# Will this change to a Trainium2 kernel pass its check?

The kernel runs 3 model parts in a row (falcon3, mt5d, qwen306) on the 8 cores of one Trainium2 chip. It is written with Tile and Bass and kept as a source tree under src/, which a build step joins into one file. The check builds it, runs it in the instruction-level simulator with the race detector on, and compares the outputs with a reference. The source before the change passes.

## The change

~~~diff
--- a/src/common/softmax.py
+++ b/src/common/softmax.py
@@ -4,9 +4,9 @@
     if other is None:
         return k.V.up(k.dve.tensor_scalar(m, m, -scale, None, ALU.mult))
     return k.V.up(k.dve.tensor_scalar(m, m, other, -scale, ALU.max, ALU.mult))
-def exps(k, out, rows, m, scale, total, after):
+def exps(k, out, rows, m, scale, after, total=None):
     k.A.wait(after)
-    return k.A.up(k.act.activation(out, rows, ACT.Exp, bias=m, scale=scale, accum_out=total))
+    return k.A.up(k.act.activation(out, rows, ACT.Exp, bias=m, scale=scale, **({} if total is None else {"accum_out": total})))
 def inverse(k, total, after, other=None):
     k.V.wait(after)
     if other is not None:
--- a/src/mt5d/attention.py
+++ b/src/mt5d/attention.py
@@ -1,8 +1,9 @@
 from src.common import softmax
 from src.common.arena import BF16
-from src.common.kernel import ALU, X
+from src.common.kernel import ACT, ALU, X
 from src.mt5d import qkv
-from src.mt5d.config import GROUPS, KEYS, SCALE
+from src.mt5d.config import GROUPS, HALVES, KEYS, SCALE
+HALF_BANKS = ((3, 7), (4, 6))
 def masked(k):
     c = k.c
     for g in range(2):
@@ -20,10 +21,10 @@
 def exps(k, g, full):
     p = k.m
     rows = k.bank[3 + g][:, 0:KEYS[g]]
-    m, r = p.small[:, g:g + 1], p.small[:, 3 + g:4 + g]
+    m = p.small[:, g:g + 1]
     k.V.wait(full)
     ready = softmax.shift(k, m, SCALE, k.V.up(k.dve.reduce_max(m, rows, X)))
-    return softmax.exps(k, p.p[g][:], rows, m, SCALE, r, ready)
+    return softmax.exps(k, p.p[g][:], rows, m, SCALE, ready)
 def turned(k, p, pT, banks, rows):
     keys, tiles, marks = p.shape[1], pT.shape[1], []
     k.P.wait(rows)
@@ -36,20 +37,17 @@
         line.wait(k.P.up(full))
         marks.append(line.up(copy(pT[0:n, lo:hi, :], b[0:n, 0:128 * (hi - lo)].rearrange("p (t n) -> p t n", n=128))))
     return marks
-def spread(k, g, inverses, bank, after):
-    k.P.wait(after)
-    for head, token, n, row in GROUPS[g]:
-        mm = softmax.spread(k, k.bank[bank][64 * head:64 * head + 64, token:token + n], inverses, slice(row, row + n))
-    return k.P.up(mm)
-def weighed(k, g, v, pT, keys, bank, turns):
+def weighed(k, g, v, pT, keys, turns):
+    c, tiles, marks = k.c, range(-(-keys // 128)), []
     k.P.wait(*turns)
-    tiles = range(-(-keys // 128))
-    for head, token, n, row in GROUPS[g]:
-        for t in tiles:
-            at = slice(0, min(128, keys - 128 * t))
-            mm = k.pe.matmul(k.bank[bank][64 * head:64 * head + 64, token:token + n], v[at, t, 64 * head:64 * head + 64],
-                             pT[at, t, row:row + n], start=t == 0, stop=t == tiles[-1], skip_group_check=True)
-    return k.P.up(mm)
+    for bank, lhsT in zip(HALF_BANKS[g // 2], (lambda at, t, head: c.ones[at, 0:64], lambda at, t, head: v[at, t, 64 * head:64 * head + 64])):
+        for head, token, n, row in GROUPS[g]:
+            for t in tiles:
+                at = slice(0, min(128, keys - 128 * t))
+                mm = k.pe.matmul(k.bank[bank][64 * head:64 * head + 64, token:token + n], lhsT(at, t, head), pT[at, t, row:row + n],
+                                 start=t == 0, stop=t == tiles[-1], skip_group_check=True)
+        marks.append(k.P.up(mm))
+    return marks
 def run(k):
     p = k.m
     qkv.run(k)
@@ -57,22 +55,20 @@
     full = [scores(k, g) for g in range(3)]
     done = [exps(k, g, full[g]) for g in range(3)]
     qkv.turn_v(k)
-    turns = []
-    for g in range(3):
-        r = p.small[:, 3 + g:4 + g]
-        inverse = softmax.inverse(k, r, done[g])
-        banks = [(g, 0, k.V, k.dve.tensor_copy)] + [(3 + g, 1, k.A, k.act.copy)] * (g == 2)
-        turns.append(turned(k, p.p[g], p.pT[g], banks, done[g]))
-        total = spread(k, g, r, 3, inverse)
+    turns = [turned(k, p.p[g], p.pT[g], [(g, 0, k.V, k.dve.tensor_copy)] + [(3 + g, 1, k.A, k.act.copy)] * (g == 2), done[g]) for g in range(3)]
     k.P.wait(p.v_in)
-    for g in range(3):
-        mm = weighed(k, g, p.v, p.pT[g], KEYS[g], 7, turns[g])
-    divided(k, mm, total)
-def divided(k, full, total):
+    marks = [weighed(k, g, p.v, p.pT[g], KEYS[g], turns[g]) for g in range(3)]
+    for t in range(2):
+        divided(k, t, *marks[t + 1])
+def divided(k, t, sums, full):
     p = k.m
-    k.A.wait(total)
-    k.V.wait(k.A.up(k.act.copy(p.inv[:], k.bank[3][:, 0:192])), full)
-    p.mix_in = k.V.up(k.dve.tensor_tensor(p.mix[:], k.bank[7][:, 0:192], p.inv[:], ALU.mult))
+    lo, n = HALVES[t]
+    total, mix = (k.bank[i][:, lo:lo + n] for i in HALF_BANKS[t])
+    inv = p.inv[:, lo:lo + n]
+    k.A.wait(sums)
+    k.A.wait(k.A.up(k.act.activation(inv, total, ACT.Ln)))
+    k.V.wait(k.A.up(k.act.activation(inv, inv, ACT.Exp, scale=-1.0)), full)
+    p.mix_in = k.V.up(k.dve.tensor_tensor(p.mix[:, lo:lo + n], mix, inv, ALU.mult))
 def send(k, n):
     k.x.gather(k.m.mix_all[n][:], k.m.mix[:], "R p f -> S p R f")
 
--- a/src/mt5d/cross.py
+++ b/src/mt5d/cross.py
@@ -19,26 +19,23 @@
     k.A.wait(x_in)
     return x_in, k.A.up(k.act.copy(p.h[:, at, tokens], x))
 def squares(k, i, x_in):
-    x = k.m.x[(slice(None), *part(i))]
-    k.G.wait(x_in)
-    return k.G.up(k.pool.tensor_tensor(k.m.sq[(slice(None), *part(i))], x, x, ALU.mult))
+    p, at = k.m, (slice(None), *part(i))
+    k.A.wait(x_in)
+    return k.A.up(k.act.activation(p.sq[at], p.x[at], ACT.Square))
 def q(k, t, bank, tiles):
     p = k.m
     lo, n = HALVES[t]
     for j in tiles:
         mm = k.pe.matmul(bank[:, 0:n], p.wcq[:, j, :], p.h[:, j, lo:lo + n], start=j == 0, stop=j == 5)
     return mm
-def factors(k, t, bank, after):
+def sums(k, t, bank, after):
     p = k.m
     lo, n = HALVES[t]
-    r, minus = (p.small[:, i + t:i + t + 1] for i in (R, MINUS))
     k.P.wait(*after)
     for row in range(0, 128, n):
         for j in range(6):
             mm = k.pe.matmul(bank[row:row + n, 0:1], p.sq[:, j, lo:lo + n], k.c.ones[:, 0:1], start=j == 0, stop=j == 5)
-    read, ready = norms.power(k, r, bank[:, 0:1], DIM, k.P.up(mm))
-    k.G.wait(ready)
-    return read, k.G.up(k.pool.tensor_scalar(minus, r, -1.0, None, ALU.mult))
+    return k.P.up(mm)
 def scores(k, g):
     p = k.m
     for head, token, n, row in GROUPS[g]:
@@ -46,58 +43,63 @@
         for bank, lo, hi in ((g, 0, 512), (3 + g, 512, 640)):
             mm = k.pe.matmul(k.bank[bank][row:row + n, 0:hi - lo], p.qk[half, 0, token:token + n], p.ck[half, lo:hi], start=True, stop=True)
     return k.P.up(mm)
-def maxima(k, g, full, ready):
+def maxima(k, g, full, factor):
     p = k.m
-    m, m2, minus = (p.small[:, i:i + 1] for i in (g, 3 + g, MINUS + g // 2))
+    m, m2, r, minus = (p.small[:, i:i + 1] for i in (g, 3 + g, R + g // 2, MINUS + g // 2))
     k.V.wait(full)
     k.dve.reduce_max(m, k.bank[g][:], X)
-    k.V.wait(k.V.up(k.dve.reduce_max(m2, k.bank[3 + g][:, 0:128], X)), ready)
+    last = k.V.up(k.dve.reduce_max(m2, k.bank[3 + g][:, 0:128], X))
+    if g != 1:
+        k.V.wait(factor)
+        last = k.V.up(k.dve.tensor_scalar(minus, r, -1.0, None, ALU.mult))
+    k.V.wait(last)
     return k.V.up(k.dve.scalar_tensor_tensor(m, m, m2, minus, ALU.max, ALU.mult))
 def exps(k, g, ready):
     p = k.m
-    m, r, r2, scale = (p.small[:, i:i + 1] for i in (g, 6 + g, 9 + g, R + g // 2))
-    softmax.exps(k, p.cp[g][:, 0:512], k.bank[g][:], m, scale, r, ready)
-    return softmax.exps(k, p.cp[g][:, 512:640], k.bank[3 + g][:, 0:128], m, scale, r2, ready)
+    m, scale = (p.small[:, i:i + 1] for i in (g, R + g // 2))
+    softmax.exps(k, p.cp[g][:, 0:512], k.bank[g][:], m, scale, ready)
+    return softmax.exps(k, p.cp[g][:, 512:640], k.bank[3 + g][:, 0:128], m, scale, ready)
 def run(k):
     p = k.m
     mix, w = p.mix_all[0], p.wo
     k.P.wait(*p.w_in["wo"], *p.w_in["wcq"])
     full = [k.P.up(out.product(k, out.side_by_side(k.bank[u], 144, 2 * u), w, mix, (2 * u, 2 * u + 1), 0, 144)) for u in range(3)]
-    marks = [stream(k, u, full[u]) for u in range(3)]
-    sq = [squares(k, u, marks[u][0]) for u in range(3)]
-    side = out.side_by_side(k.bank[7], 48)
+    side, marks, sq = out.side_by_side(k.bank[7], 48), [], []
+    for u in range(3):
+        marks.append(stream(k, u, full[u]))
+        if u < 2:
+            sq.append(squares(k, u, marks[u][0]))
     k.P.wait(marks[1][1])
     q(k, 0, k.bank[6], range(4))
     out.product(k, side, w, mix, (0, 1, 2), 144, 48)
     k.P.wait(marks[2][1])
     q_in = k.P.up(q(k, 0, k.bank[6], (4, 5)))
     full = k.P.up(out.product(k, side, w, mix, (3, 4, 5), 144, 48, first=False))
+    sq.append(squares(k, 2, marks[2][0]))
     k.A.wait(q_in)
     q_in = k.A.up(k.act.activation(p.qk[:, 0, 0:128], k.bank[6][:, 0:128], ACT.Copy, scale=SCALE))
+    factor = norms.rsqrt(k, p.small[:, R:R + 1], k.bank[5][:, 0:1], DIM, sums(k, 0, k.bank[5], sq))
     x_in, h_in = stream(k, 3, full)
+    late = squares(k, 3, x_in)
     k.P.wait(q_in)
-    first = scores(k, 0)
-    read, factor = factors(k, 0, k.bank[5], sq)
-    ready = [maxima(k, 0, first, factor)]
+    ready = [maxima(k, 0, scores(k, 0), factor)]
     second = scores(k, 1)
     k.P.wait(h_in)
     q_in = k.P.up(q(k, 1, k.bank[7], range(6)))
     k.V.wait(q_in)
     q_in = k.V.up(k.dve.tensor_scalar(p.qk[:, 0, 128:192], k.bank[7][:, 0:64], SCALE, None, ALU.mult))
     ready.append(maxima(k, 1, second, factor))
-    read, factor = factors(k, 1, k.bank[5], [squares(k, 3, x_in), read])
+    read, factor = norms.power(k, p.small[:, R + 1:R + 2], k.bank[5][:, 0:1], DIM, sums(k, 1, k.bank[5], [late, factor]))
     k.P.wait(q_in, read)
     ready.append(maxima(k, 2, scores(k, 2), factor))
     done = [exps(k, g, ready[g]) for g in range(3)]
-    turns = []
-    for g in range(3):
-        r, r2 = (p.small[:, i + g:i + g + 1] for i in (6, 9))
-        inverse = softmax.inverse(k, r, done[g], r2)
-        banks = [(g, 0, k.V, k.dve.tensor_copy)] + [(3 + g, 2, k.A, k.act.copy)] * (g == 2)
-        turns.append(attention.turned(k, p.cp[g], p.cpT[g], banks, done[g]))
-        total = attention.spread(k, g, r, 3, inverse)
+    turn = lambda g: attention.turned(k, p.cp[g], p.cpT[g], [(g, 0, k.V, k.dve.tensor_copy)] + [(3 + g, 2, k.A, k.act.copy)] * (g == 2), done[g])
+    weigh = lambda g: attention.weighed(k, g, p.cv, p.cpT[g], 640, turns[g])
+    turns = [turn(0), turn(1)]
     k.P.wait(*p.cv_in)
-    for g in range(3):
-        mm = attention.weighed(k, g, p.cv, p.cpT[g], 640, 7, turns[g])
-    attention.divided(k, mm, total)
+    marks = [weigh(0)]
+    turns.append(turn(2))
+    marks += [weigh(1), weigh(2)]
+    for t in range(2):
+        attention.divided(k, t, *marks[t + 1])
 
--- a/src/qwen306/attention.py
+++ b/src/qwen306/attention.py
@@ -22,8 +22,8 @@
     k.dve.reduce_max(m2, p.s2[:], X)
     k.V.wait(full)
     ready = softmax.shift(k, m, SCALE, k.V.up(k.dve.reduce_max(m, b[:], X)), m2)
-    softmax.exps(k, p.p[:, 0:512], b[:], m, SCALE, r, ready)
-    done = softmax.exps(k, p.p[:, 512:528], p.s2[:], m, SCALE, r2, ready)
+    softmax.exps(k, p.p[:, 0:512], b[:], m, SCALE, ready, r)
+    done = softmax.exps(k, p.p[:, 512:528], p.s2[:], m, SCALE, ready, r2)
     p.p_in, p.inverse = done, softmax.inverse(k, r, done, r2)
 def turned(k, A, B, C):
     p, c, r = k.q, k.c, k.q.small[:, 2:3]
~~~

## Review

The change reworks the mt5d attention and cross-attention normalisation. What does src/mt5d/attention.py hold before the change, and which banks, tiles and waits does it use?

~~~text
$ cat -n src/mt5d/attention.py | sed -n '1,80p'
1	from src.common import softmax
2	from src.common.arena import BF16
3	from src.common.kernel import ALU, X
4	from src.mt5d import qkv
5	from src.mt5d.config import GROUPS, KEYS, SCALE
6	def masked(k):
7	    c = k.c
8	    for g in range(2):
9	        k.pe.matmul(k.bank[3 + g][:, 0:128], c.ident[:], c.causal[:], start=True, stop=True)
10	    for rows in (slice(64), slice(64, 128)):
11	        k.pe.matmul(k.bank[5][rows, 128:192], c.ident[rows, rows], c.causal[rows, rows], start=True, stop=True)
12	def scores(k, g):
13	    p, n = k.m, KEYS[g]
14	    b = k.bank[3 + g]
15	    k.P.wait(p.qk_in)
16	    for head, token, rows, row in GROUPS[g]:
17	        half = slice(64 * head, 64 * head + 64)
18	        mm = k.pe.matmul(b[row:row + rows, 0:n], p.qk[half, 0, token:token + rows], p.qk[half, 1, 0:n], start=False, stop=True, skip_group_check=True)
19	    return k.P.up(mm)
20	def exps(k, g, full):
21	    p = k.m
22	    rows = k.bank[3 + g][:, 0:KEYS[g]]
23	    m, r = p.small[:, g:g + 1], p.small[:, 3 + g:4 + g]
24	    k.V.wait(full)
25	    ready = softmax.shift(k, m, SCALE, k.V.up(k.dve.reduce_max(m, rows, X)))
26	    return softmax.exps(k, p.p[g][:], rows, m, SCALE, r, ready)
27	def turned(k, p, pT, banks, rows):
28	    keys, tiles, marks = p.shape[1], pT.shape[1], []
29	    k.P.wait(rows)
30	    for i, (bank, lo, line, copy) in enumerate(banks):
31	        hi = banks[i + 1][1] if i + 1 < len(banks) else tiles
32	        n = min(128, keys - 128 * lo)
33	        b = k.bank[bank].bitcast(BF16)
34	        for t in range(lo, hi):
35	            full = k.pe.transpose(b[0:n, 128 * (t - lo):128 * (t - lo) + 128], p[:, 128 * t:128 * t + n], k.c.ident[:])
36	        line.wait(k.P.up(full))
37	        marks.append(line.up(copy(pT[0:n, lo:hi, :], b[0:n, 0:128 * (hi - lo)].rearrange("p (t n) -> p t n", n=128))))
38	    return marks
39	def spread(k, g, inverses, bank, after):
40	    k.P.wait(after)
41	    for head, token, n, row in GROUPS[g]:
42	        mm = softmax.spread(k, k.bank[bank][64 * head:64 * head + 64, token:token + n], inverses, slice(row, row + n))
43	    return k.P.up(mm)
44	def weighed(k, g, v, pT, keys, bank, turns):
45	    k.P.wait(*turns)
46	    tiles = range(-(-keys // 128))
47	    for head, token, n, row in GROUPS[g]:
48	        for t in tiles:
49	            at = slice(0, min(128, keys - 128 * t))
50	            mm = k.pe.matmul(k.bank[bank][64 * head:64 * head + 64, token:token + n], v[at, t, 64 * head:64 * head + 64],
51	                             pT[at, t, row:row + n], start=t == 0, stop=t == tiles[-1], skip_group_check=True)
52	    return k.P.up(mm)
53	def run(k):
54	    p = k.m
55	    qkv.run(k)
56	    masked(k)
57	    full = [scores(k, g) for g in range(3)]
58	    done = [exps(k, g, full[g]) for g in range(3)]
59	    qkv.turn_v(k)
60	    turns = []
61	    for g in range(3):
62	        r = p.small[:, 3 + g:4 + g]
63	        inverse = softmax.inverse(k, r, done[g])
64	        banks = [(g, 0, k.V, k.dve.tensor_copy)] + [(3 + g, 1, k.A, k.act.copy)] * (g == 2)
65	        turns.append(turned(k, p.p[g], p.pT[g], banks, done[g]))
66	        total = spread(k, g, r, 3, inverse)
67	    k.P.wait(p.v_in)
68	    for g in range(3):
69	        mm = weighed(k, g, p.v, p.pT[g], KEYS[g], 7, turns[g])
70	    divided(k, mm, total)
71	def divided(k, full, total):
72	    p = k.m
73	    k.A.wait(total)
74	    k.V.wait(k.A.up(k.act.copy(p.inv[:], k.bank[3][:, 0:192])), full)
75	    p.mix_in = k.V.up(k.dve.tensor_tensor(p.mix[:], k.bank[7][:, 0:192], p.inv[:], ALU.mult))
76	def send(k, n):
77	    k.x.gather(k.m.mix_all[n][:], k.m.mix[:], "R p f -> S p R f")
~~~

The file shows bank 3 for inverses, bank 7 for weighted values, banks 3 to 5 for scores, banks 0 to 2 and 5 for transposes. What are GROUPS, HALVES and KEYS in the config?

~~~text
$ cat -n src/mt5d/config.py | sed -n '1,60p'
1	DIM = 768
2	TILES = 6
3	OWN = 24
4	TOKENS = 192
5	ACTIVE = 6
6	SCALE = 0.125
7	HALVES = ((0, 128), (128, 64))
8	GROUPS = (((0, 0, 128, 0),), ((1, 0, 128, 0),), ((0, 128, 64, 0), (1, 128, 64, 64)))
9	KEYS = (128, 128, 192)
~~~

How does src/mt5d/cross.py order its matmuls, squares and factors before the change?

~~~text
$ cat -n src/mt5d/cross.py | sed -n '1,80p'
1	from src.common import norms, softmax
2	from src.common.kernel import ACT, ALU, X
3	from src.mt5d import attention, out
4	from src.mt5d.config import DIM, GROUPS, HALVES, SCALE
5	PARTS = (((0, 1), 0, 6), ((2, 3), 0, 6), ((4, 5), 0, 6), (tuple(range(6)), 6, 2))
6	R, MINUS = 12, 14
7	def part(i):
8	    tiles, core, n = PARTS[i]
9	    return slice(tiles[0], tiles[-1] + 1), slice(24 * core, 24 * core + 24 * n)
10	def stream(k, i, full):
11	    p = k.m
12	    tiles, core, n = PARTS[i]
13	    at, tokens = part(i)
14	    bank = k.bank[(0, 1, 2, 7)[i]][:, 0:24 * n * len(tiles)]
15	    x = p.x[:, at, tokens]
16	    y0 = p.y0_all[:, core:core + n, :].rearrange("p r (i n) -> p i r n", i=6)[:, at]
17	    k.V.wait(full)
18	    x_in = k.V.up(k.dve.tensor_tensor(x.rearrange("p i (r n) -> p i r n", n=24), bank.rearrange("p (i r n) -> p i r n", r=n, n=24), y0, ALU.add))
19	    k.A.wait(x_in)
20	    return x_in, k.A.up(k.act.copy(p.h[:, at, tokens], x))
21	def squares(k, i, x_in):
22	    x = k.m.x[(slice(None), *part(i))]
23	    k.G.wait(x_in)
24	    return k.G.up(k.pool.tensor_tensor(k.m.sq[(slice(None), *part(i))], x, x, ALU.mult))
25	def q(k, t, bank, tiles):
26	    p = k.m
27	    lo, n = HALVES[t]
28	    for j in tiles:
29	        mm = k.pe.matmul(bank[:, 0:n], p.wcq[:, j, :], p.h[:, j, lo:lo + n], start=j == 0, stop=j == 5)
30	    return mm
31	def factors(k, t, bank, after):
32	    p = k.m
33	    lo, n = HALVES[t]
34	    r, minus = (p.small[:, i + t:i + t + 1] for i in (R, MINUS))
35	    k.P.wait(*after)
36	    for row in range(0, 128, n):
37	        for j in range(6):
38	            mm = k.pe.matmul(bank[row:row + n, 0:1], p.sq[:, j, lo:lo + n], k.c.ones[:, 0:1], start=j == 0, stop=j == 5)
39	    read, ready = norms.power(k, r, bank[:, 0:1], DIM, k.P.up(mm))
40	    k.G.wait(ready)
41	    return read, k.G.up(k.pool.tensor_scalar(minus, r, -1.0, None, ALU.mult))
42	def scores(k, g):
43	    p = k.m
44	    for head, token, n, row in GROUPS[g]:
45	        half = slice(64 * head, 64 * head + 64)
46	        for bank, lo, hi in ((g, 0, 512), (3 + g, 512, 640)):
47	            mm = k.pe.matmul(k.bank[bank][row:row + n, 0:hi - lo], p.qk[half, 0, token:token + n], p.ck[half, lo:hi], start=True, stop=True)
48	    return k.P.up(mm)
49	def maxima(k, g, full, ready):
50	    p = k.m
51	    m, m2, minus = (p.small[:, i:i + 1] for i in (g, 3 + g, MINUS + g // 2))
52	    k.V.wait(full)
53	    k.dve.reduce_max(m, k.bank[g][:], X)
54	    k.V.wait(k.V.up(k.dve.reduce_max(m2, k.bank[3 + g][:, 0:128], X)), ready)
55	    return k.V.up(k.dve.scalar_tensor_tensor(m, m, m2, minus, ALU.max, ALU.mult))
56	def exps(k, g, ready):
57	    p = k.m
58	    m, r, r2, scale = (p.small[:, i:i + 1] for i in (g, 6 + g, 9 + g, R + g // 2))
59	    softmax.exps(k, p.cp[g][:, 0:512], k.bank[g][:], m, scale, r, ready)
60	    return softmax.exps(k, p.cp[g][:, 512:640], k.bank[3 + g][:, 0:128], m, scale, r2, ready)
61	def run(k):
62	    p = k.m
63	    mix, w = p.mix_all[0], p.wo
64	    k.P.wait(*p.w_in["wo"], *p.w_in["wcq"])
65	    full = [k.P.up(out.product(k, out.side_by_side(k.bank[u], 144, 2 * u), w, mix, (2 * u, 2 * u + 1), 0, 144)) for u in range(3)]
66	    marks = [stream(k, u, full[u]) for u in range(3)]
67	    sq = [squares(k, u, marks[u][0]) for u in range(3)]
68	    side = out.side_by_side(k.bank[7], 48)
69	    k.P.wait(marks[1][1])
70	    q(k, 0, k.bank[6], range(4))
71	    out.product(k, side, w, mix, (0, 1, 2), 144, 48)
72	    k.P.wait(marks[2][1])
73	    q_in = k.P.up(q(k, 0, k.bank[6], (4, 5)))
74	    full = k.P.up(out.product(k, side, w, mix, (3, 4, 5), 144, 48, first=False))
75	    k.A.wait(q_in)
76	    q_in = k.A.up(k.act.activation(p.qk[:, 0, 0:128], k.bank[6][:, 0:128], ACT.Copy, scale=SCALE))
77	    x_in, h_in = stream(k, 3, full)
78	    k.P.wait(q_in)
79	    first = scores(k, 0)
80	    read, factor = factors(k, 0, k.bank[5], sq)
~~~

The groups are now known: tokens 0 to 127 of head 0 and 1, and tokens 128 to 191 of both in group 2. The hazards are reuse of banks 3, 4, 6, 7; an inverse under Ln; the ones tile; the order on ScalarE; and bank 5. What does the rest of cross.py do?

~~~text
$ cat -n src/mt5d/cross.py | sed -n '76,110p'
76	    q_in = k.A.up(k.act.activation(p.qk[:, 0, 0:128], k.bank[6][:, 0:128], ACT.Copy, scale=SCALE))
77	    x_in, h_in = stream(k, 3, full)
78	    k.P.wait(q_in)
79	    first = scores(k, 0)
80	    read, factor = factors(k, 0, k.bank[5], sq)
81	    ready = [maxima(k, 0, first, factor)]
82	    second = scores(k, 1)
83	    k.P.wait(h_in)
84	    q_in = k.P.up(q(k, 1, k.bank[7], range(6)))
85	    k.V.wait(q_in)
86	    q_in = k.V.up(k.dve.tensor_scalar(p.qk[:, 0, 128:192], k.bank[7][:, 0:64], SCALE, None, ALU.mult))
87	    ready.append(maxima(k, 1, second, factor))
88	    read, factor = factors(k, 1, k.bank[5], [squares(k, 3, x_in), read])
89	    k.P.wait(q_in, read)
90	    ready.append(maxima(k, 2, scores(k, 2), factor))
91	    done = [exps(k, g, ready[g]) for g in range(3)]
92	    turns = []
93	    for g in range(3):
94	        r, r2 = (p.small[:, i + g:i + g + 1] for i in (6, 9))
95	        inverse = softmax.inverse(k, r, done[g], r2)
96	        banks = [(g, 0, k.V, k.dve.tensor_copy)] + [(3 + g, 2, k.A, k.act.copy)] * (g == 2)
97	        turns.append(attention.turned(k, p.cp[g], p.cpT[g], banks, done[g]))
98	        total = attention.spread(k, g, r, 3, inverse)
99	    k.P.wait(*p.cv_in)
100	    for g in range(3):
101	        mm = attention.weighed(k, g, p.cv, p.cpT[g], 640, 7, turns[g])
102	    attention.divided(k, mm, total)
~~~

The lines so far call norms.power with a bank argument. The change calls norms.rsqrt. Does src/common/norms.py define rsqrt, with what arguments, engine and return value?

~~~text
$ cat -n src/common/norms.py | sed -n '1,60p'
1	from src.common.consts import EPS
2	from src.common.kernel import ACT, ALU
3	def rsqrt(k, out, total, dim, after):
4	    k.A.wait(after)
5	    k.A.wait(k.A.up(k.act.activation(out, total, ACT.Ln, bias=k.c.eps[0:out.shape[0], :], scale=1.0 / dim)))
6	    return k.A.up(k.act.activation(out, out, ACT.Exp, scale=-0.5))
7	def power(k, out, total, dim, after):
8	    k.V.wait(after)
9	    read = k.V.up(k.dve.tensor_scalar(out, total, 1.0 / dim, EPS, ALU.mult, ALU.add))
10	    k.G.wait(read)
11	    return read, k.G.up(k.pool.tensor_tensor(out, out, k.c.power[0:out.shape[0], 0:out.shape[1]], ALU.pow))
12	def across(k, out, col, diag, bank, t, after):
13	    c = k.c
14	    k.V.wait(after)
15	    d = k.V.up(k.dve.tensor_scalar(diag[:, t, :], c.ident_f[:], col, None, ALU.mult))
16	    k.P.wait(d)
17	    mm = k.P.up(k.pe.matmul(bank[:, 0:128], c.ones_f[:], diag[:, t, :], start=True, stop=True))
18	    k.A.wait(mm)
19	    return k.A.up(k.act.copy(out, bank[:, 0:128]))
20	class Columns:
21	    def __init__(self, k, tiles, tokens, dim, sq, factor):
22	        self.k, self.tiles, self.tokens, self.dim = k, tiles, tokens, dim
23	        self.sq, self.factor, self.read = sq, factor, None
24	    def begin(self, x, gain, after, out):
25	        k = self.k
26	        r = self.tiles // 2
27	        k.V.wait(after)
28	        wide = k.c.col(gain).unsqueeze(3).to_broadcast([128, r, 2, self.tokens])
29	        split = "p (r m) n -> p r m n"
30	        self.ready = k.V.up(k.dve.tensor_tensor(out[:].rearrange(split, m=2), x.rearrange(split, m=2), wide, ALU.mult))
31	        self.square(x, after)
32	    def square(self, x, after):
33	        k = self.k
34	        k.A.wait(after, self.read)
35	        self.squares = k.A.up(k.act.activation(self.sq[:], x, ACT.Square))
36	    def sums(self, bank, column=None):
37	        k, n = self.k, self.tokens
38	        k.P.wait(self.squares)
39	        for i in range(self.tiles):
40	            mm = k.pe.matmul(bank[:, 0:n], k.c.ones[:], self.sq[:, i, :], start=i == 0, stop=i == self.tiles - 1)
41	        if column is not None:
42	            for i in range(self.tiles):
43	                mm = k.pe.matmul(bank[0:n, 64:65], self.sq[:, i, :], k.c.ones[:, 0:1], start=False, stop=i == self.tiles - 1, skip_group_check=True)
44	        self.read = k.P.up(mm)
45	        return self.read
46	    def factors(self, bank, column=None):
47	        k, n = self.k, self.tokens
48	        mark = self.sums(bank, column)
49	        done = rsqrt(k, self.factor[:], bank[:, 0:n], self.dim, mark)
50	        if column is not None:
51	            done = rsqrt(k, column, bank[0:n, 64:65], self.dim, mark)
52	        return done
~~~

The attention code waits and signals through k.P, k.V, k.A and k.G. What are they in src/common/kernel.py, and where do wait and up come from?

~~~text
$ cat -n src/common/kernel.py | sed -n '1,80p'
1	import concourse.bass as bass
2	from concourse import mybir
3	from src.common.arena import BF16, Arena
4	from src.common.lines import Engine, Line
5	from src.common.stream import Batch, Stream
6	ACT = mybir.ActivationFunctionType
7	ALU = mybir.AluOpType
8	X = mybir.AxisListType.X
9	ds = bass.ds
10	class Kernel:
11	    def __init__(self, tc, ins, outs):
12	        self.tc, self.nc, self.ins, self.outs = tc, tc.nc, ins, outs
13	        self.counters, self.section = [], None
14	        nc = tc.nc
15	        self.P, self.A, self.V, self.G, self.S = (Line(self, e, n) for e, n in (
16	            (nc.tensor, "pe"), (nc.scalar, "act"), (nc.vector, "dve"), (nc.gpsimd, "pool"), (nc.sync, "sp")))
17	        self.pe, self.act, self.dve, self.pool = (Engine(line) for line in (self.P, self.A, self.V, self.G))
18	        self.sp = nc.sync
19	        self.arena = Arena(nc)
20	        self.bank = self.arena.bank
21	        self.w = Stream(self)
22	        self.batch = [Batch(self, f"c{i}", line) for i, line in enumerate((self.A, self.A, self.G))]
23	        self.y0_all = nc.dram_tensor("y0_all", [256, 2048], BF16)
24	        self.y1_all = nc.dram_tensor("y1_all", [192, 768], BF16)
~~~

The change reads c.ones over 64 columns and writes p.inv by halves. Where in src/ are the ones, inv, sq, pT and cpT tiles made, and with what types?

~~~text
$ grep -rnE '\bones\b|\binv\b|\bsq\b|mt5d.*small|\bcpT\b|\bpT\b' src
src/schedule.py:177:    q.norm = Columns(k, q_config.TILES, q_config.SEQ, q_config.DIM, q.sq, q.r)
src/qwen306/plan.py:27:        self.sq = E.take("q_sq", [128, 8, 16], BF16, live)
src/qwen306/plan.py:32:        self.inv = E.take("q_inv", [128, 32], F32, live)
src/qwen306/plan.py:38:        self.pT = E.take("q_pT", [128, 5, 32], BF16, live)
src/qwen306/attention.py:36:    k.dve.tensor_copy(p.pT[0:16, 4, :].rearrange("p (j n) -> p j n", j=4), t[0:16, 512:640].rearrange("p (j n) -> p j n", j=4)[:, :, 0:8])
src/qwen306/attention.py:37:    p.pT_in = k.V.up(k.dve.tensor_copy(p.pT[:, 0:4, :].rearrange("p t (j n) -> p t j n", j=4),
src/qwen306/attention.py:42:    p.inv_in = k.A.up(k.act.copy(p.inv[:], s[:, 0:32]))
src/qwen306/attention.py:47:    k.pe.matmul(o[:, 0:32], p.v[:], p.pT[0:16, 4, :], start=True, stop=False, skip_group_check=True)
src/qwen306/attention.py:51:            mm = k.pe.matmul(o[:, 2 * i:2 * i + 2], p.v_past[:, i, t, :], p.pT[:, t, 2 * i:2 * i + 2], start=False, stop=t == 3, skip_group_check=True)
src/qwen306/attention.py:54:    p.mix_in = k.V.up(k.dve.tensor_tensor(p.mix[:], o[:, 0:32].rearrange(order, g=2), p.inv[:].rearrange(order, g=2), ALU.mult))
src/qwen306/qkv.py:29:    sq = k.A.up(k.act.activation(p.usq[:], b[:, 0:48], ACT.Square))
src/qwen306/qkv.py:30:    k.V.wait(sq, p.gains_in)
src/qwen306/qkv.py:40:    k.P.wait(sq, col)
src/common/consts.py:20:        self.ones_f, self.ones = take("ones_f", [128, 128], F32), take("ones", [128, 128], BF16)
src/common/consts.py:63:        g.memset(self.ones[:], 1.0)
src/common/norms.py:21:    def __init__(self, k, tiles, tokens, dim, sq, factor):
src/common/norms.py:23:        self.sq, self.factor, self.read = sq, factor, None
src/common/norms.py:35:        self.squares = k.A.up(k.act.activation(self.sq[:], x, ACT.Square))
src/common/norms.py:40:            mm = k.pe.matmul(bank[:, 0:n], k.c.ones[:], self.sq[:, i, :], start=i == 0, stop=i == self.tiles - 1)
src/common/norms.py:43:                mm = k.pe.matmul(bank[0:n, 64:65], self.sq[:, i, :], k.c.ones[:, 0:1], start=False, stop=i == self.tiles - 1, skip_group_check=True)
src/mt5d/cross.py:24:    return k.G.up(k.pool.tensor_tensor(k.m.sq[(slice(None), *part(i))], x, x, ALU.mult))
src/mt5d/cross.py:38:            mm = k.pe.matmul(bank[row:row + n, 0:1], p.sq[:, j, lo:lo + n], k.c.ones[:, 0:1], start=j == 0, stop=j == 5)
src/mt5d/cross.py:67:    sq = [squares(k, u, marks[u][0]) for u in range(3)]
src/mt5d/cross.py:80:    read, factor = factors(k, 0, k.bank[5], sq)
src/mt5d/cross.py:97:        turns.append(attention.turned(k, p.cp[g], p.cpT[g], banks, done[g]))
src/mt5d/cross.py:101:        mm = attention.weighed(k, g, p.cv, p.cpT[g], 640, 7, turns[g])
src/mt5d/plan.py:13:        self.sq = a.region("A", 45.75).take("m_sq", [128, 6, 192], BF16, (M_MID, M_FFN))
src/mt5d/plan.py:33:        self.l_sq, self.l_h = (B.take("m_l_" + n, [128, 6, 16], BF16, (M_FFN, M_FFN)) for n in ("sq", "h"))
src/mt5d/plan.py:47:        self.inv = S.take("m_inv", [128, 192], F32, live)
src/mt5d/plan.py:53:        self.pT = [S.take(f"m_pT{g}", [128, n, 128], BF16, (M_SELF, M_SELF)) for g, n in enumerate((1, 1, 2))]
src/mt5d/plan.py:56:        self.cpT = [S.take(f"m_cpT{g}", [128, 5, 128], BF16, (M_CROSS, M_CROSS)) for g in range(3)]
src/mt5d/attention.py:27:def turned(k, p, pT, banks, rows):
src/mt5d/attention.py:28:    keys, tiles, marks = p.shape[1], pT.shape[1], []
src/mt5d/attention.py:37:        marks.append(line.up(copy(pT[0:n, lo:hi, :], b[0:n, 0:128 * (hi - lo)].rearrange("p (t n) -> p t n", n=128))))
src/mt5d/attention.py:44:def weighed(k, g, v, pT, keys, bank, turns):
src/mt5d/attention.py:51:                             pT[at, t, row:row + n], start=t == 0, stop=t == tiles[-1], skip_group_check=True)
src/mt5d/attention.py:65:        turns.append(turned(k, p.p[g], p.pT[g], banks, done[g]))
src/mt5d/attention.py:69:        mm = weighed(k, g, p.v, p.pT[g], KEYS[g], 7, turns[g])
src/mt5d/attention.py:74:    k.V.wait(k.A.up(k.act.copy(p.inv[:], k.bank[3][:, 0:192])), full)
src/mt5d/attention.py:75:    p.mix_in = k.V.up(k.dve.tensor_tensor(p.mix[:], k.bank[7][:, 0:192], p.inv[:], ALU.mult))
(55 lines in all)
~~~

norms.rsqrt exists and works on k.A; power works on V and G; the inv tile is F32 and ones is BF16 of 128 by 128, set by a memset. How do Line.wait and Line.up in src/common/lines.py count, and what is dropped as already seen?

~~~text
$ cat -n src/common/lines.py | sed -n '1,80p'
1	class Counter:
2	    def __init__(self, k, name):
3	        self.k, self.sem, self.n, self.base, self.clocks = k, k.tc.alloc_semaphore(name), 0, 0, {}
4	        k.counters.append(self)
5	    def up(self, ins, by=1, line=None):
6	        ins.then_inc(self.sem, by)
7	        self.n += by
8	        self.clocks[self.n] = dict(line.seen)
9	        return self, self.n
10	def implies(mark, other):
11	    (who, n), (c, m) = mark, other
12	    return n >= m if who is c else who.clocks[n].get(c, 0) >= m
13	class Line(Counter):
14	    def __init__(self, k, eng, name):
15	        super().__init__(k, name)
16	        self.eng, self.seen, self.name, self.open = eng, {}, name, set()
17	    def up(self, ins):
18	        mark = super().up(ins, 1, self)
19	        for touched in self.open:
20	            self.k.section.touch(mark, *touched)
21	        self.open = set()
22	        return mark
23	    def wait(self, *marks):
24	        for m in marks:
25	            if m is None:
26	                continue
27	            who, n = m
28	            if n > who.base and n > self.seen.get(who, 0):
29	                self.eng.wait_ge(who.sem, n - who.base)
30	                for c, v in (*who.clocks[n].items(), (who, n)):
31	                    self.seen[c] = max(v, self.seen.get(c, 0))
32	class Engine:
33	    def __init__(self, line):
34	        self.line = line
35	    def __getattr__(self, name):
36	        method, line = getattr(self.line.eng, name), self.line
37	        def call(*args, **kw):
38	            named = (("out" if i == 0 else "", a) for i, a in enumerate(args))
39	            for key, a in (*named, *kw.items()):
40	                if hasattr(a, "tensor"):
41	                    line.open.add((a.tensor.name, key in ("out", "accum_out")))
42	            return method(*args, **kw)
43	        return call
44	class Section:
45	    def __init__(self, k):
46	        self.k, self.done, self.last = k, {}, {}
47	    def __enter__(self):
48	        for c in self.k.counters:
49	            c.base = c.n
50	        self.body = self.k.tc.tile_critical(done=self.done)
51	        self.body.__enter__()
52	        self.k.section = self
53	        return self
54	    def touch(self, mark, name, writes):
55	        who, n = mark
56	        self.last.setdefault((name, writes), {})[who] = n
57	    def marks(self, name):
58	        found = dict(self.last.get((name, True), {}))
59	        if not (found and name in self.k.arena.constants):
60	            for who, n in self.last.get((name, False), {}).items():
61	                found[who] = max(n, found.get(who, 0))
62	        found = list(found.items())
63	        return [m for m in found if not any(implies(o, m) for o in found if o is not m)]
64	    def __exit__(self, *exc):
65	        if exc[0] is None:
66	            for c in self.k.counters:
67	                if c.n > c.base:
68	                    self.done[c.sem, c.n - c.base] = []
69	                assert not getattr(c, "open", None), f"{c.name}: no mark behind the uses of {c.open}"
70	            for name in dict.fromkeys(name for name, _ in self.last):
71	                for who, n in self.marks(name):
72	                    self.done.setdefault((who.sem, n - who.base), []).append(self.k.arena.tensors[name][:])
73	        self.k.section = None
74	        return self.body.__exit__(*exc)
~~~

Line.wait is transitive through clocks. The change alters the order of the arguments of softmax.exps and drops spread. Which lines of src/ name softmax or exps at all?

~~~text
$ grep -rnE 'softmax|exps\(|HALF_BANKS|\.late\b' src
src/qwen306/attention.py:1:from src.common import softmax
src/qwen306/attention.py:24:    ready = softmax.shift(k, m, SCALE, k.V.up(k.dve.reduce_max(m, b[:], X)), m2)
src/qwen306/attention.py:25:    softmax.exps(k, p.p[:, 0:512], b[:], m, SCALE, r, ready)
src/qwen306/attention.py:26:    done = softmax.exps(k, p.p[:, 512:528], p.s2[:], m, SCALE, r2, ready)
src/qwen306/attention.py:27:    p.p_in, p.inverse = done, softmax.inverse(k, r, done, r2)
src/common/softmax.py:7:def exps(k, out, rows, m, scale, total, after):
src/mt5d/cross.py:1:from src.common import norms, softmax
src/mt5d/cross.py:56:def exps(k, g, ready):
src/mt5d/cross.py:59:    softmax.exps(k, p.cp[g][:, 0:512], k.bank[g][:], m, scale, r, ready)
src/mt5d/cross.py:60:    return softmax.exps(k, p.cp[g][:, 512:640], k.bank[3 + g][:, 0:128], m, scale, r2, ready)
src/mt5d/cross.py:91:    done = [exps(k, g, ready[g]) for g in range(3)]
src/mt5d/cross.py:95:        inverse = softmax.inverse(k, r, done[g], r2)
src/mt5d/attention.py:1:from src.common import softmax
src/mt5d/attention.py:20:def exps(k, g, full):
src/mt5d/attention.py:25:    ready = softmax.shift(k, m, SCALE, k.V.up(k.dve.reduce_max(m, rows, X)))
src/mt5d/attention.py:26:    return softmax.exps(k, p.p[g][:], rows, m, SCALE, r, ready)
src/mt5d/attention.py:42:        mm = softmax.spread(k, k.bank[bank][64 * head:64 * head + 64, token:token + n], inverses, slice(row, row + n))
src/mt5d/attention.py:58:    done = [exps(k, g, full[g]) for g in range(3)]
src/mt5d/attention.py:63:        inverse = softmax.inverse(k, r, done[g])
src/falcon3/front.py:117:    exps = attention.exps(k, 1, ready)
src/falcon3/attention.py:15:def exps(k, t, ready):
src/falcon3/attention.py:22:    return exps(k, t, maxima(k, t))
~~~

The listing shows softmax.exps callers in qwen306, mt5d attention and cross. In which order do the models' parts run in src/schedule.py, and where does it choose ACT tables?

~~~text
$ cat -n src/schedule.py | sed -n '60,139p'
60	        for group in (2, 3):
61	            load.gate_up(k, group)
62	        load.down(k, 0, 4)
63	        k.w.depth = 6
64	        ffn.finish(k, lambda: tables(k, SILU))
65	        down.first(k)
66	        down.product(k, (4, 5))
67	        m_load.attentions(k)
68	    down.send(k)
69	def mt5d(k):
70	    p = k.m
71	    with Section(k):
72	        qkv.gained(k, ("wq", "wk", "wv"), "mt5d_g_a")
73	        qkv.gained(k, ("wcq",), "mt5d_g_c")
74	        down.others(k, 6)
75	    with Section(k):
76	        tables(k, LN_EXP)
77	        p.norm.square(p.y0[:], reduce.add_up(k, 0, 4))
78	        memory.turn(k, (0, 1), (7, 0))
79	    qkv.send(k)
80	    with Section(k):
81	        k.w.hold(p.norm.factors(k.bank[5]))
82	        load.down(k, 1, 4)
83	        memory.turn(k, (2, 3, 4), (1, 2, 3))
84	    qkv.send_factors(k)
85	    with Section(k):
86	        memory.keys(k, (4, 7))
87	        memory.values(k, 6, 0, 4, k.A, k.act.copy)
88	        memory.values(k, 2, 4, 5, k.V, k.dve.tensor_copy)
89	    with Section(k):
90	        m_attention.run(k)
91	        k.w.hold(p.mix_in)
92	        m_load.plain(k, "wco", "w_co")
93	        m_load.paired(k, "gate", "w_gate")
94	        m_load.paired(k, "up", "w_up")
95	        m_load.plain(k, "down", "w_down")
96	        q_load.keys(k, 0, 8)
97	    m_attention.send(k, 0)
98	    with Section(k):
99	        down.product(k, (6, 7, 8, 9))
100	        reduce.copy(k)
101	        q_attention.zeros(k)
102	        q_qkv.gains(k)
103	    with Section(k):
104	        cross.run(k)
105	        k.w.hold(p.mix_in)
106	        q_load.front(k, "q")
107	        q_load.front(k, "kv")
108	        load.down(k, 2, 4)
109	    m_attention.send(k, 1)
110	    with Section(k):
111	        tables(k, GELU)
112	        down.product(k, (10, 11))
113	        k.turner.run(k, 6, (4, 5, 6))
114	    with Section(k):
115	        k.w.hold(m_ffn.first(k))
116	        q_load.values(k, 0, 8)
117	    m_ffn.send_next(k)
118	    with Section(k):
119	        m_ffn.stream(k, (4, 5, 6), 0, 3)
120	        m_ffn.rest(k, (4, 5, 6))
121	    m_ffn.send(k)
122	    down.send_rest(k, 0, 160)
123	def qwen306(k):
124	    p = k.q
125	    with Section(k):
126	        tables(k, LN_EXP)
127	        q_load.rest(k)
128	        k.turner.run(k, 10, (0, 1, 2))
129	    with Section(k):
130	        q_qkv.take_x(k, 4)
131	        warm(k, 7, 4)
132	        q_qkv.run(k, 4, 5, 6, 3)
133	        warm(k, 7, 5)
134	        q_attention.scores(k, 4, 5, 6)
135	        warm(k, 7, 7)
136	        q_attention.turned(k, 4, 5, 6)
137	        q_attention.mixed(k, 4)
138	        q_ffn.parts(k, p.wo, p.mix, 2, 2, p.part[0], p.mix_in, p.w_in["wo"])
139	    q_ffn.send(k, p.sum1, p.part[0])
~~~

There is no table change between LN_EXP at line 76 and GELU at 111. The self-attention calls qkv.run and qkv.turn_v before weighing. Which banks do they write and which engines read them, in particular banks 3, 4, 6 and 7?

~~~text
$ cat -n src/mt5d/qkv.py | sed -n '1,70p'
1	from src.common.arena import BF16
2	from src.common.kernel import ALU
3	def gained(k, names, gain):
4	    p = k.m
5	    for n in names:
6	        w = getattr(p, n)
7	        split = w[:].rearrange("p (r m) n -> p r m n", m=2)
8	        k.V.wait(*p.w_in[n])
9	        p.w_in[n] = [k.V.up(k.dve.tensor_tensor(split, split, k.c.col(gain).unsqueeze(3).to_broadcast([128, 3, 2, 128]), ALU.mult))]
10	def send(k):
11	    k.x.gather(k.m.y0_all[:], k.m.y0[:].rearrange("p i n -> p (i n)"), "R p f -> S p R f")
12	def send_factors(k):
13	    k.x.gather(k.m.r_all[:], k.m.r[:], "R p f -> S p R f")
14	def product(k, w, b, at=0):
15	    p = k.m
16	    for j in range(6):
17	        mm = k.pe.matmul(b[:, at:at + 192].rearrange("p (r n) -> p r n", r=8), w[:, j, :], p.y0_all[:, :, 24 * j:24 * j + 24],
18	                         start=at == 0 and j == 0, stop=j == 5, skip_group_check=True)
19	    return k.P.up(mm)
20	def factored(k, out, b, n, full):
21	    k.V.wait(full)
22	    r = k.m.r_all[:].rearrange("p r n -> p (r n)").unsqueeze(1).to_broadcast([128, n, 192])
23	    return k.V.up(k.dve.tensor_tensor(out, b[:, 0:192 * n].rearrange("p (i n) -> p i n", i=n), r, ALU.mult))
24	def run(k):
25	    p = k.m
26	    k.P.wait(*p.w_in["wq"], *p.w_in["wk"], *p.w_in["wv"])
27	    product(k, p.wq, k.bank[0])
28	    p.qk_in = factored(k, p.qk[:], k.bank[0], 2, product(k, p.wk, k.bank[0], 192))
29	    p.vT_in = factored(k, p.vT[:].unsqueeze(1), k.bank[1], 1, product(k, p.wv, k.bank[1]))
30	def turn_v(k):
31	    p = k.m
32	    b = k.bank[6].bitcast(BF16)
33	    k.P.wait(p.vT_in)
34	    k.pe.transpose(b[:, 0:128], p.vT[:, 0:128], k.c.ident[:])
35	    full = k.pe.transpose(b[0:64, 128:256], p.vT[:, 128:192], k.c.ident[:])
36	    k.A.wait(k.P.up(full))
37	    k.act.copy(p.v[:, 0, :], b[:, 0:128])
38	    p.v_in = k.A.up(k.act.copy(p.v[0:64, 1, :], b[0:64, 128:256]))
~~~

In cross the scores of groups 0 and 1 become adjacent on PE, yet cross.py lines 44 to 47 send them to banks 0, 3 and 1, 4. The open point is the numerical error of Ln and Exp on the totals. Does the changed kernel pass the check?

## Verdict

1. The change gets softmax totals from ones times pT, inverts them with Ln and Exp, and moves squares and the first factor to ScalarE.
2. Banks 3 and 4: scores were read by VectorE, then by the exps on ScalarE. PE waits for done[g] in turned before weighed writes there; lines.py carries waits through clocks.
3. Banks 6 and 7: p.v_in covers turn_v's bank 6. In cross both q_in waits precede weighed. Of the weighed calls, group 2's alone writes banks 4 and 6, so divided(0) meets no writer from group 2.
4. Bank 5: sums(1) waits for late, which is behind rsqrt on ScalarE. Scores(2) waits for read.
5. Deadlock: square 2 stands ahead of the q_in copy and rsqrt, and needs only stream 2. Side products precede sums(0) on PE, so stream 3 can finish. No cycle results.
6. small: VectorE waits for factor before minus, and for minus before its use; group 1 follows on VectorE. Power's in-place write waits for read.
7. Each group of weighed closes before the next. Ones are BF16, 128 by 128; in the second key tile of self-attention group 2, pT rows past 64 are not read.
8. ones, eps and inv are recorded by Engine. LN_EXP is loaded at schedule.py line 76 and kept to 111. Qwen's exps call follows the new signature.
9. The open point is precision: inv is F32 and totals are positive, so the error is likely small.

Forecast: passes.

## The check

~~~text
tile_stack_falcon3_mt5d_qwen306.py: 41 modules, 1857 lines
Relative error of output 0 in the simulator: 4.505e-03
Relative error of output 1 in the simulator: 7.476e-03
Relative error of output 2 in the simulator: 7.290e-03
1 passed
~~~

## What the pass rests on

The run passed with relative errors of 4.505e-03, 7.476e-03 and 7.290e-03, so the open point of precision did no harm. The patch takes away the wait for the value matmuls in divided. Does the check then report a race on bank 7?

divided in src/mt5d/attention.py inverts the sums on ScalarE without waiting for the last value matmuls of PE. The mark sums of a group covers its ones matmuls and what PE issued before them, earlier groups' value matmuls included, but not the group's own value matmuls; the later mark full covers the value matmuls into bank 7, or bank 6 for the second half. Without full, VectorE waits for the ScalarE Exp, whose clock ends at sums, so its read of bank 7 has no order with group 1's value matmul. The values are likely complete by then, but the race detector should object.

~~~diff
--- a/src/mt5d/attention.py
+++ b/src/mt5d/attention.py
@@ -67,7 +67,7 @@
     inv = p.inv[:, lo:lo + n]
     k.A.wait(sums)
     k.A.wait(k.A.up(k.act.activation(inv, total, ACT.Ln)))
-    k.V.wait(k.A.up(k.act.activation(inv, inv, ACT.Exp, scale=-1.0)), full)
+    k.V.wait(k.A.up(k.act.activation(inv, inv, ACT.Exp, scale=-1.0)))
     p.mix_in = k.V.up(k.dve.tensor_tensor(p.mix[:, lo:lo + n], mix, inv, ALU.mult))
 def send(k, n):
     k.x.gather(k.m.mix_all[n][:], k.m.mix[:], "R p f -> S p R f")
~~~

The build should pass and the run should stop with PsumBankConflict on bank7 in the mt5d self-attention, between a PE matmul write of weighed and the VectorE tensor_tensor read in divided.

~~~text
tile_stack_falcon3_mt5d_qwen306.py: 41 modules, 1857 lines
E   concourse.bass_interp.WorkerRaceCondition: Worker process crashed during simulation: 1 (exit code 1), 2 (exit code 1), 3 (exit code 1), 4 (exit code 1), 5 (exit code 1), 6 (exit code 1), 7 (exit code 1), 8 (exit code 1)
E   Worker 1 raised bass_rust.PsumBankConflict: PSUM bank conflict (core 0): DVE READ(bank7) and the earlier PE WRITE(bank7) both use PSUM bank 7, partitions 64-95, and nothing orders them: the earlier instruction is PE instruction #990 and engine DVE is only synchronized with PE instructions through #989. Two engines may not access one 2048-byte PSUM bank within the same 32-partition quadrant at the same time, reads included and whether or not their bytes overlap (here partitions 64-127 on PE and 0-127 on DVE): the bank is one single-ported RAM per partition and the hardware does not arbitrate. On trn2 the NEFF runs to completion and NRT reports TRAINIUM_NC_ERROR_TYPE_PSUM_COLLISION (NRT_EXEC_COMPLETED_WITH_ERR, code 1004), a colliding read can return corrupted data and a colliding Activation or DVE write is mostly dropped; measured for every pairing of a PE write, an Activation read or write and a DVE read or write in one block, clean across quadrants and across banks. Order the two with a semaphore wait, or put them on different banks. (neuron-cc's scheduler fences such pairs, in 
E   Prior Instruction I-1892 :  PE Matmult out=[dt.float32@bank7_set+32768:[[512, 64], [1, 128]]] in=[dt.bfloat16@timed_kernel/m_pT1_226_set:[[128, 128], [1, 128]], dt.bfloat16@timed_kernel/m_v_221_set+64:[[256, 128], [1, 64]]] start_tensor_calc=True stop_tensor_calc=True tile_size=(128, 64) tile_position=(0, 64)  update:S[pe]++1 layer=timed_kernel
E   Current Instruction I-1908 : DVE TensorTensor wait:S[act]>=49 out=[dt.bfloat16@timed_kernel/m_mix_218_set:[[192, 128], [1, 128]]] in=[dt.float32@bank7_set:[[512, 128], [1, 128]], dt.float32@timed_kernel/m_inv_219_set:[[192, 128], [1, 128]]] op=AluOpType.mult  update:S[dve]++1 layer=timed_kernel
E   Prior WRITE AP: PhysicalAccessPattern(ap=[[512, 64], [1, 128]], offset=32768, dtype=dt.float32, dynamic_ap_info=None, memref='bank7', memsetref='bank7_set', shape_register=None, bass_ap=None)
E   Current READ AP: PhysicalAccessPattern(ap=[[512, 128], [1, 128]], offset=0, dtype=dt.float32, dynamic_ap_info=None, memref='bank7', memsetref='bank7_set', shape_register=None, bass_ap=None)
E   Prior Instruction Traceback:
E     File "test_sim_stack_falcon3_mt5d_qwen306.py", line 1161, in test_tile_stack_falcon3_mt5d_qwen306
E       _rtest()
E     File "test_sim_stack_falcon3_mt5d_qwen306.py", line 867, in test_tile_stack_falcon3_mt5d_qwen306
E       _ret = tile_stack_falcon3_mt5d_qwen306_kernel(tc, ins, outs)
E     File "src/main.py:6, in tile_stack_falcon3_mt5d_qwen306_kernel
E       schedule__run(tc, ins, outs)
E     File "src/schedule.py:183, in schedule__run
E       schedule__mt5d(k)
E     File "src/schedule.py:90, in schedule__mt5d
E       mt5d_attention__run(k)
E     File "src/mt5d/attention.py:60, in mt5d_attention__run
E       marks = [mt5d_attention__weighed(k, g, p.v, p.pT[g], mt5d_config__KEYS[g], turns[g]) for g in range(3)]
E     File "src/mt5d/attention.py:47, in mt5d_attention__weighed
E       mm = k.pe.matmul(k.bank[bank][64 * head:64 * head + 64, token:token + n], lhsT(at, t, head), pT[at, t, row:row + n],
E     File "src/common/lines.py:42, in call
E       return method(*args, **kw)
E   Current Instruction Traceback:
E     File "test_sim_stack_falcon3_mt5d_qwen306.py", line 1161, in test_tile_stack_falcon3_mt5d_qwen306
E       _rtest()
E     File "test_sim_stack_falcon3_mt5d_qwen306.py", line 867, in test_tile_stack_falcon3_mt5d_qwen306
E       _ret = tile_stack_falcon3_mt5d_qwen306_kernel(tc, ins, outs)
E     File "src/main.py:6, in tile_stack_falcon3_mt5d_qwen306_kernel
E       schedule__run(tc, ins, outs)
E     File "src/schedule.py:183, in schedule__run
E       schedule__mt5d(k)
E     File "src/schedule.py:90, in schedule__mt5d
E       mt5d_attention__run(k)
E     File "src/mt5d/attention.py:62, in mt5d_attention__run
E       mt5d_attention__divided(k, t, *marks[t + 1])
E     File "src/mt5d/attention.py:71, in mt5d_attention__divided
E       p.mix_in = k.V.up(k.dve.tensor_tensor(p.mix[:, lo:lo + n], mix, inv, common_kernel__ALU.mult))
E     File "src/common/lines.py:42, in call
E       return method(*args, **kw)
E   (The other workers' errors are in this exception's `raised`, and on stderr.)
1 failed
~~~

## Why

In src/mt5d/attention.py, weighed now returns two PE marks per group: one after the ones matmuls, one after the value matmuls. In divided, ScalarE waits for the first, and VectorE waits for the ScalarE Exp and for the second, full. The changed kernel passed. With full alone removed, worker 1 raised PsumBankConflict: DVE read bank7 against PE instruction #990, group 1's value matmul, while DVE was synchronized with PE only through #989. That isolates this wait; the bank reuse, the moved squares and the new waits in cross.py were not tested separately.

In these runs the multiply held where VectorE waited for both the inverse and the last value matmul into the bank it read, and failed where it waited for the inverse alone.

Read before the verdict: src/mt5d/attention.py:1-80, src/mt5d/config.py:1-60, src/mt5d/cross.py:1-80, src/mt5d/cross.py:76-110, src/common/norms.py:1-60, src/common/kernel.py:1-80, src/common/lines.py:1-80, src/schedule.py:60-139, src/mt5d/qkv.py:1-70.
